# Will this change to a Trainium2 kernel pass its check?

The kernel runs 3 model parts in a row (gpt2xl, stablelm, starcoder3) on the 8 cores of one Trainium2 chip. It is written with Tile and Bass and kept as a source tree under src/, which a build step joins into one file. The check builds it, runs it in the instruction-level simulator with the race detector on, and compares the outputs with a reference. The source before the change passes.

## The change

~~~diff
--- a/src/chain.py
+++ b/src/chain.py
@@ -11,30 +11,36 @@
 FIRST, SECOND = CHUNKS
 def run(p):
     k, s, small, heads, att = p.k, p.scoped, p.small, p.heads, p.att
-    hT, vec = p.norm1.hT, p.small.first
-    own_h = p.shared.columns(FIRST, hT[0])
+    h, vec = p.norm1.columns, p.small.first
+    own_h = p.shared.columns(FIRST, p.norm1.hT)
     yield Lock(True)
-    swap = p.swap[0].exchange(side=False, more=p.shared.moves()).open()
-    p.prepare_first()
-    yield from s("qkv0", qkv.project_qk(k, FIRST, att, hT[0], heads, vec))
-    yield from s("qkv0", qkv.project_v(k, FIRST, att.v, hT[0], heads, small.value_bias))
+    p.shared.exchange.open()
+    p.shared.masks.build()
+    yield from s("qkv0", qkv.project_qk(k, FIRST, att, h, heads, vec))
+    maxima = attend.Maxima(k, heads)
+    for tile in FIRST.tiles:
+        yield from s("max0", maxima.scores(tile))
+    yield from s("qkv0", qkv.project_v(k, FIRST, att.v, h, heads, small.value_bias))
     yield from s("own0", p.shared.project(FIRST, own_h, att.shared, vec))
     yield from s("own1", p.shared.project(SECOND, p.norm1.own, att.shared, vec))
+    p.shared.exchange.send()
     yield Urgent(True)
-    yield from s("max0", attend.Maxima(k, heads).run(FIRST.tiles))
+    swap = p.swap[0].exchange().open()
+    p.pad_swaps()
+    for _ in FIRST.tiles:
+        yield from s("max0", maxima.turn())
     yield from s("mix0", attend.Mix(k, FIRST, heads, p.swap[0].sources()).run())
     p.wait_swap0 = swap.send()
     yield Lock(False)
     k.stream.issue(*p.wo.loads()[2:], after=p.wait_swap0)
+    yield Mark("swap0")
+    yield from s("own0", p.shared.attend(FIRST, p.swap[0].shared[HD:PARTS, :]))
     yield Urgent(False)
-    yield Mark("swap0")
-    yield from pause(EXCHANGE)
-    yield from s("own0", p.shared.attend(FIRST, p.swap[0].shared[HD:PARTS, :]))
+    yield from pause(0.4 * EXCHANGE)
     yield Urgent(True)
     yield from s("proj0", project(k, FIRST, p.wo, p.swap[0], p.own[0]))
     yield Mark("proj0")
-    p.small.flip()
-    p.small.rows3.rotation()
+    p.small.groups.flip()
     yield from urgent(s("ln2_0", p.norm2[0].run(p.own[0].x1, small.groups)))
     p.mlp = [mlp.Mlp(k, c, p.w, n, p.small.later) for c, n in zip(CHUNKS, p.norm2)]
     yield Mark("norm0")
--- a/src/common/exchange.py
+++ b/src/common/exchange.py
@@ -15,13 +15,13 @@
 def scatter(out, src, pattern, **sizes):
     return Move("rearrange", out, src, pattern, **sizes)
 class Exchange:
-    def __init__(self, k, moves, side=False, behind=()):
-        self.k, self.side, self.groups = k, side, [list(g) for g in (moves, behind) if g]
+    def __init__(self, k, moves, stream=None, behind=()):
+        self.k, self.stream, self.groups = k, stream, [list(g) for g in (moves, behind) if g]
     def add(self, behind):
         self.groups.append(list(behind))
     def open(self):
         outs = [m.out for g in self.groups for m in g]
-        self.block = self.k.tc.collective(replica_groups=GROUPS, shared_outs=outs, sems=len(self.groups), stream="side" if self.side else None)
+        self.block = self.k.tc.collective(replica_groups=GROUPS, shared_outs=outs, sems=len(self.groups), stream=self.stream)
         self.cc = self.block.__enter__()
         self.totals, self.left = [0] * len(self.groups), [(i, m) for i, g in enumerate(self.groups) for m in g]
         return self
@@ -40,6 +40,6 @@
     def send(self):
         self.push(len(self.left))
         return self.close()
-def exchange(k, moves, side=False):
-    return Exchange(k, moves, side).open().send()
+def exchange(k, moves, stream=None):
+    return Exchange(k, moves, stream).open().send()
 
--- a/src/common/sums.py
+++ b/src/common/sums.py
@@ -2,14 +2,14 @@
 from src.common.types import BF16, CORES, PARTS
 from src.common.weave import Lock, Until, pe
 class PartSum:
-    def __init__(self, k, name, groups, turns, width, side=False):
-        self.k, self.groups, self.turns, self.width, self.side = k, groups, turns, width, side
+    def __init__(self, k, name, groups, turns, width, stream=None):
+        self.k, self.groups, self.turns, self.width, self.stream = k, groups, turns, width, stream
         self.parts = k.arena.tile(name, [PARTS, CORES, width], BF16)
         self.exchange, self.follow, self.mark = None, [], None
     def turn_done(self, part, t):
         if t == self.turns - 2:
             yield Lock(True)
-            self.exchange = Exchange(self.k, self._moves(part), self.side, behind=self.follow).open()
+            self.exchange = Exchange(self.k, self._moves(part), self.stream, behind=self.follow).open()
             self.exchange.push(t + 1)
         elif t == self.turns - 1:
             self.exchange.push(1)
--- a/src/filler.py
+++ b/src/filler.py
@@ -9,26 +9,25 @@
 _, SECOND = CHUNKS
 def run(p):
     k, s, small, heads, att = p.k, p.scoped, p.small, p.heads, p.att
-    hT, vec = p.norm1.hT, p.small.first
+    h, vec = p.norm1.columns, p.small.first
     yield from pause(EXCHANGE)
-    p.norm1.order()
-    yield from s("qkv1", qkv.project_qk(k, SECOND, att, hT[1], heads, vec))
+    yield from s("qkv1", qkv.project_qk(k, SECOND, att, h, heads, vec))
     yield Until("swap0")
     p.prepare()
-    *down_loads, down_last = p.w.down_loads()
-    k.stream.issue(*p.w.up_loads(), down_last)
+    yield from s("order", p.norm1.order())
+    k.stream.issue(*p.w.up_loads(), *p.w.down_loads(), *p.small.later_loads())
     maxima, (t2, t3, t4, t5) = attend.Maxima(k, heads), SECOND.tiles
     yield from s("max1", maxima.run((t2, t3)))
     yield Until("proj0")
-    yield from s("qkv1", qkv.project_v(k, SECOND, att.v, hT[1], heads, small.value_bias))
+    yield from s("qkv1", qkv.project_v(k, SECOND, att.v, h, heads, small.value_bias))
     yield from s("max1", maxima.run((t4, t5)))
-    p.w.scale_bias()
     p.w2 = load2.Weights(k)
     yield Until("norm0")
-    k.stream.issue(*down_loads, after=p.norm2[0].wait)
+    p.small.flip_later()
+    p.w.scale_bias()
     yield from s("mix1", attend.Mix(k, SECOND, heads, p.swap[1].sources()).run())
     yield Lock(True)
-    wait = p.swap[1].exchange(side=True).open().send()
+    wait = p.swap[1].exchange("side").open().send()
     yield Lock(False)
     k.stream.issue(*p.w2.in_loads(), after=wait)
     yield Mark("swap1")
--- a/src/gpt2xl/attend.py
+++ b/src/gpt2xl/attend.py
@@ -3,7 +3,7 @@
 from src.gpt2xl.config import HD, OWN_HEADS, SCALE
 class Maxima:
     def __init__(self, k, heads):
-        self.k, self.heads, self.high = k, heads, {}
+        self.k, self.heads, self.high, self.waiting = k, heads, {}, []
     def scores(self, i):
         k, nc, c, heads = self.k, self.k.nc, self.k.consts, self.heads
         n, at = (i + 1) * PARTS, slice(i * PARTS, (i + 1) * PARTS)
@@ -17,12 +17,14 @@
                     nc.tensor.matmul(ps[:, b - a - PARTS : b - a], c.ident[:], c.mask_qk[:], start=False, stop=True)
                 nc.vector.tensor_reduce(high[:, h, piece : piece + 1], ps[:, : b - a], axis=ROW, op=ALU.max)
                 yield pe(b - a) + (b == n) * pe(PARTS), 0.6 * (b - a)
-        self.low = k.arena.tile("low", [PARTS, 32], BF16)
+        low = k.arena.tile("low", [PARTS, 32], BF16)
         pieces = (n - 1) // WIDE + 1
-        nc.vector.memset(self.low[:, OWN_HEADS:32], 0.0)
-        nc.vector.tensor_reduce(self.low[:, 0:OWN_HEADS], high[:, :, 0:pieces], axis=ROW, op=ALU.max, negate=True)
-    def turn(self, i, low):
+        nc.vector.memset(low[:, OWN_HEADS:32], 0.0)
+        nc.vector.tensor_reduce(low[:, 0:OWN_HEADS], high[:, :, 0:pieces], axis=ROW, op=ALU.max, negate=True)
+        self.waiting.append((i, low))
+    def turn(self):
         k, nc, heads = self.k, self.k.nc, self.heads
+        i, low = self.waiting.pop(0)
         ps = k.arena.flip()
         nc.tensor.transpose(ps[0:32, 0:PARTS], low[:], k.consts.ident[:])
         for h in range(OWN_HEADS):
@@ -33,14 +35,12 @@
                 nc.scalar.copy(out, ps[0:32, 0:PARTS])
         yield pe(PARTS), 0
     def run(self, tiles):
-        before = None
         for i in tiles:
             yield from self.scores(i)
-            if before:
-                yield from self.turn(*before)
-            before = (i, self.low)
+            if len(self.waiting) > 1:
+                yield from self.turn()
         yield 0, 1200
-        yield from self.turn(*before)
+        yield from self.turn()
 class Mix:
     def __init__(self, k, chunk, heads, send):
         self.k, self.chunk, self.heads, self.send = k, chunk, heads, send
--- a/src/gpt2xl/finish.py
+++ b/src/gpt2xl/finish.py
@@ -5,7 +5,7 @@
 class Finish:
     def __init__(self, k, chunk, own):
         self.k, self.chunk, self.own, self.every = k, chunk, own, {}
-        self.sum = PartSum(k, chunk.name("parts"), chunk.groups, chunk.turns, chunk.width, side=chunk.index == 1)
+        self.sum = PartSum(k, chunk.name("parts"), chunk.groups, chunk.turns, chunk.width, stream="side" if chunk.index else None)
         self.y = k.arena.tile(chunk.name("y0"), [PARTS, chunk.width], BF16)
     def add(self, piece=0):
         yield from self.sum.add(self.y, self.own.x1, COL, piece)
--- a/src/gpt2xl/ln1.py
+++ b/src/gpt2xl/ln1.py
@@ -13,7 +13,8 @@
         self.k, tile = k, k.arena.tile
         self.x = [tile("x", [PARTS, D], BF16) for _ in FIRST.tiles] + [tile("x_own1", [SECOND.n, D], BF16)]
         self.rows = []
-        self.hT = [tile(c.name("hT"), [PARTS, KT, c.tokens], BF16) for c in CHUNKS]
+        self.hT = tile("hT0", [PARTS, KT, FIRST.tokens], BF16)
+        self.hT1 = tile("hT1", [PARTS, KT, SECOND.tokens], BF16)
         self.own = tile("h1_own", [PARTS, KT, SECOND.n], BF16)
         self.every = tile("h1_every", [PARTS, CORES, KT, SECOND.n], BF16)
     def loads(self):
@@ -22,7 +23,7 @@
         own = x[ds(self.k.rank * SECOND.n + SECOND.start, SECOND.n), :]
         return out, Load([self.x[2]], [(self.x[2][:], own)])
     def prepare(self):
-        for t in (self.hT[0], self.own):
+        for t in (self.hT, self.own):
             self.k.nc.gpsimd.memset(t[LAST:PARTS, KT - 1, :], 0.0)
     def _stats(self, x, mv):
         v = self.k.nc.vector
@@ -73,7 +74,7 @@
                     nc.tensor.transpose(view[: rows_of(kt), i, j * PARTS : (j + 1) * PARTS], self.rows[j][:, kt * PARTS : kt * PARTS + rows_of(kt)], k.consts.ident[:])
             for i, kt in enumerate(kts):
                 r = slice(0, rows_of(kt))
-                gain, bias, out = vec.col("g_a", kt, r), vec.col("b_a", kt, r), self.hT[0][r, kt, :]
+                gain, bias, out = vec.col("g_a", kt, r), vec.col("b_a", kt, r), self.hT[r, kt, :]
                 if kt % 2:
                     nc.vector.tensor_scalar(out, view[r, i, :], gain, bias, op0=ALU.mult, op1=ALU.add)
                 else:
@@ -88,10 +89,15 @@
         temp = k.arena.tile("ln1_temp", [PARTS, full, n], F32)
         scale_shift(k, self.own[:, 0:full, :], view[:, 0:full, :], vec.cols("g_a", full), vec.cols("b_a", full), temp[:])
         nc.vector.tensor_scalar(self.own[low, full, :], view[low, full, :], vec.col("g_a", full, low), vec.col("b_a", full, low), op0=ALU.mult, op1=ALU.add)
-        self.wait = exchange(k, [gather(self.every[:].rearrange("p r k n -> p r (k n)"), self.own[:].rearrange("p k n -> p (k n)"), "R p f -> S p R f")], side=True)
+        self.wait = exchange(k, [gather(self.every[:].rearrange("p r k n -> p r (k n)"), self.own[:].rearrange("p k n -> p (k n)"), "R p f -> S p R f")], "side")
     def order(self):
-        out = self.hT[1][:].rearrange("p k (r n) -> p r k n", r=CORES)
-        half = CORES // 2
-        for r in (slice(0, half), slice(half, CORES)):
-            self.k.nc.vector.tensor_copy(out[:, r], self.every[:, r])
+        out, few = self.hT1[:].rearrange("p k (r n) -> p r k n", r=CORES), 2
+        for a in range(0, CORES, few):
+            self.k.nc.vector.tensor_copy(out[:, a : a + few], self.every[:, a : a + few])
+            yield 0, 1500
+    def columns(self, chunk, kt, tile=None):
+        if tile is None:
+            return self.every[:, :, kt, :] if chunk is SECOND else self.hT[:, kt, :]
+        at = tile * PARTS - chunk.start
+        return (self.hT1 if chunk is SECOND else self.hT)[:, kt, at : at + PARTS]
 
--- a/src/gpt2xl/plan.py
+++ b/src/gpt2xl/plan.py
@@ -17,7 +17,9 @@
         Item("ln1_temp", (KT - 1) * 64, F32, "ln1", "qkv0"),
         *[Item("ln1_" + n, w, F32, "ln1", "ln1", bufs=3) for n, w in (("bn", 24), ("mv", 3), ("newton", 4))],
         Item("ln1_sums", 2, F32, "ln1", "ln1"),
+        Item("hT0", KT * 256, BF16, "ln1", "qkv0"),
         Item("h1_every", KT * 512, BF16, "ln1", "qkv1"),
+        Item("hT1", KT * 512, BF16, "qkv0", "qkv1"),
         Item("h1_own", KT * 64, BF16, "ln1", "qkv1"),
         *[Item(n, KT * PARTS, BF16, "ln1", "qkv1") for n in ("w_q", "w_k", "w_qk")],
         *[Item(n, KT * OWN_COLS, BF16, "ln1", "qkv1") for n in ("w_v", "w_shared")],
@@ -33,8 +35,8 @@
         Item("w_up_tail", UP, BF16, "qkv0", "up1b"),
         Item("w_down_last", D, BF16, "qkv0", "down1b"),
         Item("v_ones", T // PARTS * OWN_HEADS * (HD + 2), BF16, "ln1", "att1"),
-        Item("high", 2 * OWN_HEADS, F32, "qkv1", "att1", bufs=3),
-        Item("low", 32, BF16, "qkv1", "att1", bufs=3),
+        Item("high", 2 * OWN_HEADS, F32, "qkv0", "att1", bufs=3),
+        Item("low", 32, BF16, "qkv0", "att1", bufs=3),
         Item("prob", WIDE, BF16, "qkv1", "att1", bufs=4),
         Item("rec", OWN_HEADS, F32, "qkv1", "att1", bufs=4),
         Item("mix_rows", OWN_HEADS * HD, BF16, "qkv1", "att1", bufs=4),
@@ -56,7 +58,6 @@
     x1_from, h2_from = ("up0", "up0") if c.index else (proj, norm)
     rows = [
         ("avg", PARTS, F32, "ln1", norm), ("xg_own", c.width, BF16, "ln1", proj), ("x1", c.width, F32, x1_from, end),
-        ("hT", KT * c.tokens, BF16, "ln1", "qkv0" if c.index == 0 else "qkv1"),
         ("send_pair", CORES * n, BF16, att, proj), ("send_third", CORES * n, BF16, att, proj),
         ("mix_pair", CORES * n, BF16, att, proj), ("mix_third", (CORES + 1) * n, BF16, att, proj),
         ("mix_shared", n, BF16, "ln1", proj), ("mask_own", c.tokens, BF16, "ln1", "att1"), ("own_keys", c.tokens, F32, "ln1", "ln1"),
--- a/src/gpt2xl/qkv.py
+++ b/src/gpt2xl/qkv.py
@@ -17,19 +17,18 @@
     def max_rows(self, h, count):
         first = 0 if h == 1 else HD
         return slice(first, first + count)
-def project_qk(k, chunk, w, hT, heads, vec):
+def project_qk(k, chunk, w, h, heads, vec):
     nc, n = k.nc, chunk.tokens
     q, key = heads.q, heads.k
     for weights, bias, low, high in ((w.q, "b_q", q[0][LOW], q[1][HIGH]), (w.key, "b_k", key[0][LOW], key[1][HIGH]), (w.third, "b_qk", q[2][LOW], key[2][LOW])):
         ps = k.arena.acc()
-        yield from product(k, ps[:, :n], [(weights[:, kt, :], hT[:, kt, :]) for kt in range(KT)])
+        yield from product(k, ps[:, :n], [(weights[:, kt, :], h(chunk, kt)) for kt in range(KT)])
         cols = slice(chunk.start, chunk.end)
         nc.vector.tensor_scalar(low[:, cols], ps[LOW, :n], vec.col(bias, 0, LOW), None, op0=ALU.add)
         nc.scalar.activation(high[:, cols], ps[HIGH, :n], ACT.Identity, bias=vec.col(bias, 0, HIGH))
-def project_v(k, chunk, w, hT, heads, bias, tiles=None):
-    for t in tiles or chunk.tiles:
-        at = t * PARTS - chunk.start
+def project_v(k, chunk, w, h, heads, bias):
+    for t in chunk.tiles:
         ps = k.arena.acc()
-        yield from product(k, ps[:, :OWN_COLS], [(hT[:, kt, at : at + PARTS], w[:, kt, :]) for kt in range(KT)])
+        yield from product(k, ps[:, :OWN_COLS], [(h(chunk, kt, t), w[:, kt, :]) for kt in range(KT)])
         k.nc.vector.tensor_tensor(heads.v[:, t, :, 0:HD], ps[:, :OWN_COLS].rearrange("p (h e) -> p h e", e=HD), bias[:], ALU.add)
 
--- a/src/gpt2xl/shared.py
+++ b/src/gpt2xl/shared.py
@@ -1,4 +1,4 @@
-from src.common.exchange import gather
+from src.common.exchange import Exchange, gather
 from src.common.matmul import product
 from src.common.types import ACT, ALU, BF16, CORES, F32, NEG, PARTS, ROW, WIDE, ds
 from src.common.weave import pe
@@ -37,9 +37,10 @@
         self.k = k
         tile = k.arena.tile
         self.masks = Masks(k)
+        self.q = [tile(c.name("own_q"), [HD, c.n], BF16) for c in CHUNKS]
         self.own = [tile(c.name("own_kv"), [PARTS, c.n], BF16) for c in CHUNKS]
-        self.q = [tile(c.name("own_q"), [HD, c.n], BF16) for c in CHUNKS]
         self.kv = [tile(c.name("all_kv"), [PARTS, CORES, c.n], BF16) for c in CHUNKS]
+        self.exchange = Exchange(k, [gather(kv[:], own[:], "R p n -> S p R n") for kv, own in zip(self.kv, self.own)], "keys")
         self.v = tile("shared_v", [PARTS, 6, HD], BF16)
     def columns(self, c, hT):
         out = self.k.arena.tile(c.name("own_h"), [PARTS, KT, c.n], BF16)
@@ -56,8 +57,6 @@
         ps = k.arena.acc()
         yield from product(k, ps[LOW, 0:n], [(w[:, kt, PARTS : PARTS + HD], h[:, kt, :]) for kt in range(KT)], 7)
         nc.vector.tensor_scalar(self.q[c.index][:], ps[LOW, 0:n], vec.col("b_q_shared", 0, LOW), None, op0=ALU.add)
-    def moves(self):
-        return [gather(kv[:], own[:], "R p n -> S p R n") for kv, own in zip(self.kv, self.own)]
     def attend(self, c, out):
         k, nc, n, i = self.k, self.k.nc, c.n, c.index
         ident = k.consts.ident
--- a/src/gpt2xl/swap.py
+++ b/src/gpt2xl/swap.py
@@ -17,13 +17,12 @@
         self.k.nc.gpsimd.memset(self.shared[0:1, :], 1.0)
     def sources(self):
         return [self.send_pair[:], self.send_third[:]]
-    def exchange(self, side, more=()):
+    def exchange(self, stream=None):
         return Exchange(self.k, [
             scatter(self.pair[:], self.send_pair[:], PATTERN),
             scatter(self.third[0:HD, 1 : CORES + 1, :], self.send_third[:], PATTERN),
             scatter(self.third[HD:PARTS, 0:CORES, :], self.send_third[:], PATTERN),
-            *more,
-        ], side)
+        ], stream)
     def operands(self, w):
         out = [(self.pair[:, r, :], w.pair[r // 4][:, r % 4, :]) for r in range(CORES)]
         out += [(self.third[:, 2 * j + 1, :], w.third[:, j, :]) for j in range(CORES // 2)]
--- a/src/program.py
+++ b/src/program.py
@@ -30,7 +30,7 @@
         k.stream.issue(own)
         self.att = load.Attention(k)
         self.own = [load.OwnRows(k, c) for c in CHUNKS]
-        k.stream.issue(*self.att.loads(), *small.later_loads(), *(o.load() for o in self.own))
+        k.stream.issue(*self.att.loads(), small.groups.load(), *(o.load() for o in self.own))
         norm.prepare()
         self.heads = qkv.Heads(k)
         k.consts.masks()
@@ -40,11 +40,10 @@
             norm.flip_first(small.first)
             norm.flip_own(small.first)
         self.wo = load.Out(k)
-        k.stream.issue(*self.wo.loads()[:2], after=norm.wait)
+        k.stream.issue(*self.wo.loads()[:2])
         self.shared = SharedHead(k)
         self.swap = [Swap(k, c) for c in CHUNKS]
-    def prepare_first(self):
-        self.shared.masks.build()
+    def pad_swaps(self):
         self.wo.pad()
         for s in self.swap:
             s.prepare()
--- a/src/small.py
+++ b/src/small.py
@@ -48,8 +48,9 @@
         flat = self.value_bias[:].rearrange("p h e -> p (h e)")
         return [self.first.load(), Load([self.value_bias], [(flat, own.partition_broadcast(PARTS))])]
     def later_loads(self):
-        return [self.groups.load(), self.later.load(), self.groups3.load(), self.rows3.load()]
-    def flip(self):
-        for part in (self.groups, self.later, self.groups3):
+        return [self.later.load(), self.groups3.load(), self.rows3.load()]
+    def flip_later(self):
+        for part in (self.later, self.groups3):
             part.flip()
+        self.rows3.rotation()
 
--- a/src/starcoder3/out.py
+++ b/src/starcoder3/out.py
@@ -26,7 +26,7 @@
         for c in range(4):
             cols = slice(c * OUT_COL, (c + 1) * OUT_COL)
             moves.append(gather(self.out[:, :, cols], self.y[c * SLOT : c * SLOT + B], "R p c -> S p R c"))
-        self.exchange = Exchange(k, moves, side=True)
+        self.exchange = Exchange(k, moves, "side")
     def write(self, queue):
         queue.dma_start(self.k.outs[2][:, :].rearrange("s (r c) -> s r c", r=CORES), self.out[:])
 def project(k, every, w, small, x, y):
~~~

## Review

The diff moves hT0 and hT1 in src/gpt2xl/plan.py, gives hT1 the span qkv0 to qkv1, and starts high and low at qkv0. Which bytes and phases do these items and their neighbours in the plan have?

~~~text
$ cat -n src/gpt2xl/plan.py | sed -n '1,80p'
1	from src.common.arena import Item
2	from src.common.types import BF16, CORES, F32, PARTS, WIDE
3	from src.gpt2xl.config import CHUNKS, COL, D, HD, KT, MAIN_KT, OWN_COLS, OWN_HEADS, T, UP, UP_TILES
4	def shared():
5	    out = [
6	        Item("ident", PARTS, BF16, "ln1", "end"),
7	        Item("mask_qk", PARTS, BF16, "ln1", "att1"),
8	        Item("mask_kq", PARTS, BF16, "ln1", "att1"),
9	        Item("vec_first_rows", PARTS, BF16, "ln1", "ln1"),
10	        Item("vec_first", 30, F32, "ln1", "qkv1"),
11	        Item("same32", PARTS, F32, "ln1", "qkv1"),
12	        Item("same64", PARTS, F32, "ln1", "qkv1"),
13	        Item("b_v", OWN_COLS, BF16, "ln1", "qkv1"),
14	        Item("x", D, BF16, "ln1", "ln1", bufs=2),
15	        Item("x_own1", D, BF16, "ln1", "ln1"),
16	        Item("ln1_n", D, BF16, "ln1", "qkv0", bufs=4),
17	        Item("ln1_temp", (KT - 1) * 64, F32, "ln1", "qkv0"),
18	        *[Item("ln1_" + n, w, F32, "ln1", "ln1", bufs=3) for n, w in (("bn", 24), ("mv", 3), ("newton", 4))],
19	        Item("ln1_sums", 2, F32, "ln1", "ln1"),
20	        Item("h1_every", KT * 512, BF16, "ln1", "qkv1"),
21	        Item("h1_own", KT * 64, BF16, "ln1", "qkv1"),
22	        *[Item(n, KT * PARTS, BF16, "ln1", "qkv1") for n in ("w_q", "w_k", "w_qk")],
23	        *[Item(n, KT * OWN_COLS, BF16, "ln1", "qkv1") for n in ("w_v", "w_shared")],
24	        *[Item("own_" + n, w, F32, "ln1", "qkv1") for n, w in (("ranks", 8), ("rank", 1), ("row", 1), ("step", 2))],
25	        Item("shared_v", 6 * HD, BF16, "qkv0", "att1"),
26	        Item("own_stats", 8, F32, "qkv1", "att1"),
27	        Item("own_p", 768, BF16, "qkv1", "att1"),
28	        Item("own_pt", 6 * HD, BF16, "qkv1", "att1"),
29	        Item("wo_pair0", 4 * D, BF16, "ln1", "proj1"),
30	        Item("wo_pair1", 4 * D, BF16, "ln1", "proj1"),
31	        Item("wo_third", CORES // 2 * D, BF16, "ln1", "proj1"),
32	        Item("wo_shared", D, BF16, "ln1", "proj1"),
33	        Item("w_up_tail", UP, BF16, "qkv0", "up1b"),
34	        Item("w_down_last", D, BF16, "qkv0", "down1b"),
35	        Item("v_ones", T // PARTS * OWN_HEADS * (HD + 2), BF16, "ln1", "att1"),
36	        Item("high", 2 * OWN_HEADS, F32, "qkv1", "att1", bufs=3),
37	        Item("low", 32, BF16, "qkv1", "att1", bufs=3),
38	        Item("prob", WIDE, BF16, "qkv1", "att1", bufs=4),
39	        Item("rec", OWN_HEADS, F32, "qkv1", "att1", bufs=4),
40	        Item("mix_rows", OWN_HEADS * HD, BF16, "qkv1", "att1", bufs=4),
41	        Item("ln2_m", 2, F32, "proj0", "down0", bufs=2),
42	        Item("ln2_bn", 12, F32, "proj0", "down0", bufs=2),
43	        Item("ln2", 4, F32, "proj0", "down0", bufs=2),
44	        Item("ln2_newton", 4, F32, "proj0", "down0", bufs=2),
45	        Item("ln2_rows", 2 * COL, BF16, "proj0", "down0"),
46	        Item("ln2_temp", MAIN_KT * 32, F32, "proj0", "down0"),
47	        Item("ln2_tail_temp", PARTS, F32, "proj0", "down0"),
48	    ]
49	    out += [Item(f"w_up{b}", 4 * UP, BF16, "qkv0", "up1b") for b in range(3)]
50	    out += [Item(f"w_down{i}", 2 * D, BF16, "qkv0", "down1b") for i in range(3)]
51	    return out + [Item(f"{n}{h}", T, BF16, "ln1", "att1") for n in "qk" for h in range(OWN_HEADS)]
52	LIVES = (("qkv1", "proj0", "att1", "up0", "down0", "up1"), ("att1", "proj1", "down0", "up1", "down1b", "out3"))
53	def of_chunk(c, att, proj, norm, up, down, end):
54	    n = c.n
55	    last_up = "up1b" if c.index else up
56	    x1_from, h2_from = ("up0", "up0") if c.index else (proj, norm)
57	    rows = [
58	        ("avg", PARTS, F32, "ln1", norm), ("xg_own", c.width, BF16, "ln1", proj), ("x1", c.width, F32, x1_from, end),
59	        ("hT", KT * c.tokens, BF16, "ln1", "qkv0" if c.index == 0 else "qkv1"),
60	        ("send_pair", CORES * n, BF16, att, proj), ("send_third", CORES * n, BF16, att, proj),
61	        ("mix_pair", CORES * n, BF16, att, proj), ("mix_third", (CORES + 1) * n, BF16, att, proj),
62	        ("mix_shared", n, BF16, "ln1", proj), ("mask_own", c.tokens, BF16, "ln1", "att1"), ("own_keys", c.tokens, F32, "ln1", "ln1"),
63	        ("own_query", 1, F32, "ln1", "ln1"), ("own_kv", n, BF16, "qkv0", "att1"), ("own_q", n, BF16, "qkv0", "att1"),
64	        ("all_kv", CORES * n, BF16, "qkv0", "att1"), ("own_h", KT * n, BF16, "ln1", "qkv1"), ("h2_own", MAIN_KT * n, BF16, h2_from, up),
65	        ("h2_own_tail", 4 * n, BF16, h2_from, up), ("h2", CORES * MAIN_KT * n, BF16, h2_from, last_up),
66	        ("h2_tail", CORES * n, BF16, "ln1", last_up), ("hidden", len(UP_TILES) * c.tokens, BF16, up, down),
67	        ("part", c.turns * D, BF16, "up1b" if c.index else down, end), ("y0", c.width, BF16, "up1b" if c.index else down, end),
68	        ("parts", CORES * c.width, BF16, "up1b" if c.index else down, end),
69	    ]
70	    return [Item(c.name(name), *rest) for name, *rest in rows]
71	def items():
72	    return shared() + [item for c, lives in zip(CHUNKS, LIVES) for item in of_chunk(c, *lives)]
~~~

The plan gives element counts, dtypes and phase spans but no offsets: hT1, which starts at ln1 in line 59, gets a qkv0 start in the diff, and w_up0 to w_up2 and w_down0 to w_down2 start at qkv0 too. Which lines in src define the Arena that places an Item, and the phase list?

~~~text
$ grep -rnE 'class Arena|class Item|PHASES|"max0"|"order"|"qkv0"|def scoped|def flip\(|def acc\(|stream=|"side"|class Stream' src
src/starcoder3/norm.py:32:    def flip(self, rows, small):
src/starcoder3/cache.py:19:    def flip(self, pair):
src/starcoder3/attend.py:30:def flip(k, count, p):
src/chain.py:19:    yield from s("qkv0", qkv.project_qk(k, FIRST, att, hT[0], heads, vec))
src/chain.py:20:    yield from s("qkv0", qkv.project_v(k, FIRST, att.v, hT[0], heads, small.value_bias))
src/chain.py:24:    yield from s("max0", attend.Maxima(k, heads).run(FIRST.tiles))
src/common/arena.py:4:class Item:
src/common/arena.py:34:class Arena:
src/common/arena.py:48:    def acc(self):
src/common/arena.py:50:    def flip(self, dtype=BF16):
src/common/stream.py:5:class Stream:
src/common/vectors.py:27:    def flip(self):
src/common/vectors.py:48:    def flip(self):
src/common/exchange.py:24:        self.block = self.k.tc.collective(replica_groups=GROUPS, shared_outs=outs, sems=len(self.groups), stream="side" if self.side else None)
src/small.py:52:    def flip(self):
src/phases.py:2:    "ln1", "qkv0", "qkv1", "proj0", "att1", "up0", "proj1", "down0", "up1", "gate2", "down2", "up1b", "down1a", "down1b",
src/program.py:16:    def scoped(self, name, stage):
src/gpt2xl/project.py:49:    def flip(self, rows, vec):
src/gpt2xl/plan.py:16:        Item("ln1_n", D, BF16, "ln1", "qkv0", bufs=4),
src/gpt2xl/plan.py:17:        Item("ln1_temp", (KT - 1) * 64, F32, "ln1", "qkv0"),
src/gpt2xl/plan.py:25:        Item("shared_v", 6 * HD, BF16, "qkv0", "att1"),
src/gpt2xl/plan.py:33:        Item("w_up_tail", UP, BF16, "qkv0", "up1b"),
src/gpt2xl/plan.py:34:        Item("w_down_last", D, BF16, "qkv0", "down1b"),
src/gpt2xl/plan.py:49:    out += [Item(f"w_up{b}", 4 * UP, BF16, "qkv0", "up1b") for b in range(3)]
src/gpt2xl/plan.py:50:    out += [Item(f"w_down{i}", 2 * D, BF16, "qkv0", "down1b") for i in range(3)]
src/gpt2xl/plan.py:59:        ("hT", KT * c.tokens, BF16, "ln1", "qkv0" if c.index == 0 else "qkv1"),
src/gpt2xl/plan.py:63:        ("own_query", 1, F32, "ln1", "ln1"), ("own_kv", n, BF16, "qkv0", "att1"), ("own_q", n, BF16, "qkv0", "att1"),
src/gpt2xl/plan.py:64:        ("all_kv", CORES * n, BF16, "qkv0", "att1"), ("own_h", KT * n, BF16, "ln1", "qkv1"), ("h2_own", MAIN_KT * n, BF16, h2_from, up),
src/stablelm/norm.py:37:    def flip(self, rows, small):
~~~

The grep pointed to src/common/arena.py for Item, Arena, acc and flip, src/phases.py for the phase names, and src/program.py line 16 for scoped. How does the Arena place items: one fixed offset each, or slots that wait, and how many PSUM buffers stand behind acc and flip?

~~~text
$ cat -n src/common/arena.py | sed -n '1,75p'
1	from src.common.types import BANK, BF16, F32, PARTS, size_of
2	from src.phases import INDEX
3	LIMIT = 207 * 1024
4	class Item:
5	    def __init__(self, name, elements, dtype, first, last, bufs=1):
6	        self.name, self.bufs = name, bufs
7	        self.each = (elements * size_of(dtype) + 31) // 32 * 32
8	        self.nbytes = self.each * bufs
9	        self.first, self.last = INDEX[first], INDEX[last]
10	def meet(a, b):
11	    return a.first <= b.last and b.first <= a.last
12	def first_fit(items):
13	    offsets, done, height = {}, [], 0
14	    for it in items:
15	        at = 0
16	        for other in sorted((o for o in done if meet(o, it)), key=lambda o: offsets[o.name]):
17	            if at + it.nbytes <= offsets[other.name]:
18	                break
19	            at = max(at, offsets[other.name] + other.nbytes)
20	        offsets[it.name] = at
21	        height = max(height, at + it.nbytes)
22	        done.append(it)
23	    return height, offsets
24	def place(items):
25	    tries = []
26	    for weight in (0, 1, 2, 4, 8, 16, 64):
27	        order = sorted(items, key=lambda i: (-(i.last - i.first + weight) * i.nbytes, i.name))
28	        tries.append(first_fit(order))
29	        order = sorted(items, key=lambda i: (-(i.last - i.first + 1) // (weight + 1), -i.nbytes, i.name))
30	        tries.append(first_fit(order))
31	    height, offsets = min(tries, key=lambda t: t[0])
32	    assert height <= LIMIT, f"the plan needs {height} bytes a partition"
33	    return offsets
34	class Arena:
35	    def __init__(self, tc, stack, items):
36	        self.items = {i.name: i for i in items}
37	        assert len(self.items) == len(items)
38	        self.offsets = place(items)
39	        self.pool = stack.enter_context(tc.sbuf_pool(name="arena", bufs=1))
40	        self.psum = stack.enter_context(tc.psum_pool(name="psum", bufs=2))
41	    def tile(self, name, shape, dtype):
42	        item, elements = self.items[name], 1
43	        for d in shape[1:]:
44	            elements *= d
45	        used = (elements * size_of(dtype) + 31) // 32 * 32
46	        assert used == item.each or (used < item.each and item.bufs == 1), (name, shape)
47	        return self.pool.tile(list(shape), dtype, name=name, tag=name, bufs=item.bufs, offset=self.offsets[name])
48	    def acc(self):
49	        return self.psum.tile([PARTS, BANK // 4], F32, name="acc", tag="acc", bufs=6)
50	    def flip(self, dtype=BF16):
51	        return self.psum.tile([PARTS, BANK // size_of(dtype)], dtype, name="flip" + str(size_of(dtype)), tag="flip", bufs=2)
~~~

The first grep showed scoped at line 16 of src/program.py, and the diff changes that file's setup order. Which tiles are made in what order there, and which loads stand on the stream?

~~~text
$ cat -n src/program.py | sed -n '1,80p'
1	from src.gpt2xl import load, qkv
2	from src.gpt2xl.config import CHUNKS
3	from src.gpt2xl.ln1 import Norm1
4	from src.gpt2xl.project import Norm2
5	from src.gpt2xl.shared import SharedHead
6	from src.gpt2xl.swap import Swap
7	from src.small import SmallInputs
8	from src.stablelm.finish import Finish as Finish2
9	from src.stablelm.norm import Norm as NormStable
10	from src.starcoder3 import out as out3
11	from src.starcoder3 import qkv as qkv3
12	from src.starcoder3.norm import Norm as Norm3
13	class Program:
14	    def __init__(self, k):
15	        self.k = k
16	    def scoped(self, name, stage):
17	        while True:
18	            with self.k.nc.named_scope(name):
19	                step = next(stage, None)
20	            if step is None:
21	                return
22	            yield step
23	    def start(self):
24	        k = self.k
25	        norm = self.norm1 = Norm1(k)
26	        first, own = norm.loads()
27	        k.stream.issue(*first)
28	        small = self.small = SmallInputs(k)
29	        k.stream.issue(*small.first_loads(), queue=k.nc.scalar)
30	        k.stream.issue(own)
31	        self.att = load.Attention(k)
32	        self.own = [load.OwnRows(k, c) for c in CHUNKS]
33	        k.stream.issue(*self.att.loads(), *small.later_loads(), *(o.load() for o in self.own))
34	        norm.prepare()
35	        self.heads = qkv.Heads(k)
36	        k.consts.masks()
37	        with k.nc.named_scope("ln1"):
38	            norm.normalize()
39	            small.first.flip()
40	            norm.flip_first(small.first)
41	            norm.flip_own(small.first)
42	        self.wo = load.Out(k)
43	        k.stream.issue(*self.wo.loads()[:2], after=norm.wait)
44	        self.shared = SharedHead(k)
45	        self.swap = [Swap(k, c) for c in CHUNKS]
46	    def prepare_first(self):
47	        self.shared.masks.build()
48	        self.wo.pad()
49	        for s in self.swap:
50	            s.prepare()
51	    def prepare(self):
52	        k = self.k
53	        self.norm2 = [Norm2(k, c) for c in CHUNKS]
54	        self.stable = NormStable(k)
55	        self.norm3 = Norm3(k)
56	        for n in (*self.norm2, self.stable, self.norm3):
57	            n.prepare()
58	        self.w = load.Mlp(k)
59	        self.w.pad()
60	        self.finish2 = Finish2(k)
61	        self.finish2.prepare()
62	        self.pad = qkv3.query_pad(k)
63	        self.residual3 = out3.Residual(k)
~~~

Offsets are fixed by first_fit from declared phases (arena.py lines 12-33), while Norm1 in the diff creates hT1 during ln1, before its declared qkv0 start; psum gives acc 6 buffers and flip 2. Which library lines handle a tile given an explicit offset, overlap with another tag, and release?

~~~text
$ grep -rnE 'offset: ?(int|Optional)|offset is not None|overlap|def release|def tile\(|def collective|shared_outs|stream: ' lib/concourse
(library or docs, not printed)
~~~

The library grep placed the tile signature with an offset at lib/concourse/tile_rust.pyi line 111 onward, but showed no rule for overlap and no collective signature. Which pages in docs state what a tile at a given offset waits for, and what the stream of a collective means?

~~~text
$ grep -rnE 'offset=|same bytes|bytes of (an|the) (earlier|older|other)|stream=|tc\.collective|shared_outs|collective.*(stream|order)|stream.*collective' docs
(library or docs, not printed)
~~~

The grep pointed to docs/trainium-docs/programming-models/02-tile.md lines 48-62 for offset tiles, line 87 for writes from other cores and line 329 for collectives. Does a tile on shared bytes wait from its creation or from its first write, and what do remote writers need? Lines 44-90 should state both.

~~~text
$ cat -n docs/trainium-docs/programming-models/02-tile.md | sed -n '44,90p'
(library or docs, not printed)
~~~

Line 329 of 02-tile.md speaks of collectives that share replica_groups and stream, and the diff adds a third stream named keys, whose exchange is opened and sent before swap 0 opens. Which order and semaphore rules bind open streams at once? Lines 300-345 are read for that.

~~~text
$ cat -n docs/trainium-docs/programming-models/02-tile.md | sed -n '300,345p'
(library or docs, not printed)
~~~

The page answers in line 48: for a tile placed by offset, it is the first write that waits, for the last use of the tiles written before on those bytes; so the wait of hT1 begins at order(), not in Norm1. The diff moves the loads of later, groups3 and rows3 into src/filler.py after swap0. Which plan items do they use, with which phases?

~~~text
$ grep -rnE 'later|groups3|rows3|_rows"|"_rows|_rows\b.*Item|Item\(.*_rows|VecRows|class .*Rows|INDEX|"out3"|rotation|Item\(.*(group|vec)|\.flip\(\)' src
src/starcoder3/norm.py:24:        rows = tile("n3_rows", [PARTS, COL], BF16)
src/starcoder3/norm.py:34:        ps = k.arena.flip()
src/starcoder3/norm.py:39:        scale_shift(k, self.own[:, 0:16, :], view, small.groups3.main("g_a"), small.groups3.main("b_a"), temp[:])
src/starcoder3/norm.py:41:            cols = [small.later.cols(key, BLOCKS, first=BLOCKS * g) for key in ("g_a_dup", "b_a_dup")]
src/starcoder3/plan.py:7:        Item("bias_rows", 2 * QC + 2 * KC, BF16, "ln1", "out3"),
src/starcoder3/plan.py:8:        Item("ones_row", SLOT, BF16, "ln1", "out3"),
src/starcoder3/plan.py:13:        *[Item(f"w_o3_{i}", HEADS // 2 * QC, BF16, "up1b", "out3") for i in range(2)],
src/starcoder3/plan.py:17:        Item("n3_rows", PREV // 4, BF16, "up1b", "down1b"),
src/starcoder3/plan.py:23:        Item("q_rows", CORES * QC, BF16, "down1b", "att3"),
src/starcoder3/plan.py:24:        Item("k_rows", CORES * KC, BF16, "down1b", "att3"),
src/starcoder3/plan.py:34:        Item("mix3_own", HEADS * SEQS, BF16, "down1b", "out3"),
src/starcoder3/plan.py:35:        Item("mix3_every", CORES * HEADS * SEQS, BF16, "down1b", "out3"),
src/starcoder3/plan.py:36:        Item("mix3_t", HEADS * SLOT, BF16, "out3", "out3"),
src/starcoder3/plan.py:37:        Item("x3", OUT_COL, BF16, "ln1", "out3"),
src/starcoder3/plan.py:38:        Item("y2_own", OUT_COL, BF16, "out3", "end"),
src/starcoder3/plan.py:39:        Item("y2", CORES * QC, BF16, "out3", "end"),
src/starcoder3/cache.py:23:            ps = k.arena.flip()
src/starcoder3/attend.py:35:        ps = k.arena.flip()
src/starcoder3/attend.py:74:        ps = k.arena.flip()
src/starcoder3/load.py:29:        self.bias = tile("bias_rows", [1, 2 * QC + 2 * KC], BF16)
src/starcoder3/load.py:42:    def rotation(self):
src/starcoder3/qkv.py:13:class NewRows:
src/starcoder3/qkv.py:17:        self.q = tile("q_rows", [SEQS, CORES, QC], BF16)
src/starcoder3/qkv.py:18:        self.key = tile("k_rows", [SEQS, CORES, KC], BF16)
src/starcoder3/qkv.py:40:    ps = k.arena.flip()
src/chain.py:36:    p.small.flip()
src/chain.py:37:    p.small.rows3.rotation()
src/chain.py:39:    p.mlp = [mlp.Mlp(k, c, p.w, n, p.small.later) for c, n in zip(CHUNKS, p.norm2)]
src/tail.py:18:    yield from s("qkv3", projection.run(p.w3, p.norm3.h, small.rows3))
src/tail.py:26:        qkv3.turn(k, new, small.rows3, p.pad, p.cache.keys)
src/tail.py:44:    with k.nc.named_scope("out3"):
src/tail.py:45:        out3.project(k, share.every, p.w3, small.rows3, p.residual3.x, store.y)
src/common/arena.py:2:from src.phases import INDEX
src/common/arena.py:9:        self.first, self.last = INDEX[first], INDEX[last]
src/common/order.py:3:def hold(k, later, earlier, reason):
src/common/order.py:4:    k.tc.add_manual_dep(later, earlier.ins.name, SYNC, reason=reason)
src/common/vectors.py:24:        self.raw = self.k.arena.tile(self.name + "_rows", [n, PARTS], BF16)
src/common/vectors.py:29:        ps = k.arena.flip()
src/common/vectors.py:46:        self.raw = self.k.arena.tile(self.name + "_rows", [4 * len(self.sources), self.width], BF16)
src/common/vectors.py:52:        ps = k.arena.flip()
(79 lines in all)
~~~

Those lines placed the row tiles of vectors at src/common/vectors.py 24 and 46 but did not show their phases; that stays open. The diff also moves flip of later and scale_bias behind Until norm0 in src/filler.py. What does the chain yield after Mark norm0, before it uses later or the scaled bias?

~~~text
$ cat -n src/chain.py | sed -n '30,90p'
30	    yield Mark("swap0")
31	    yield from pause(EXCHANGE)
32	    yield from s("own0", p.shared.attend(FIRST, p.swap[0].shared[HD:PARTS, :]))
33	    yield Urgent(True)
34	    yield from s("proj0", project(k, FIRST, p.wo, p.swap[0], p.own[0]))
35	    yield Mark("proj0")
36	    p.small.flip()
37	    p.small.rows3.rotation()
38	    yield from urgent(s("ln2_0", p.norm2[0].run(p.own[0].x1, small.groups)))
39	    p.mlp = [mlp.Mlp(k, c, p.w, n, p.small.later) for c, n in zip(CHUNKS, p.norm2)]
40	    yield Mark("norm0")
41	    yield from pause(EXCHANGE)
42	    yield Until("swap1")
43	    p.mlp[0].prepare()
44	    yield from s("up0", p.mlp[0].up())
45	    yield Until("proj1")
46	    finish = p.finish = Finish(k, FIRST, p.own[0])
47	    finish.sum.follow, finish.sum.mark = p.norm2[1].moves(), "rows1"
48	    yield from s("down0", p.mlp[0].down(finish.sum.turn_done))
49	    yield Mark("sum0")
50	    yield from pause(SUM)
51	    yield Urgent(True)
52	    yield from s("norm2", finish.add())
53	    yield from s("norm2", p.stable.run(finish.y, small, finish.store()))
54	    yield Urgent(False)
55	    p.w3, p.cache = load3.Weights(k), Cache(k)
56	    k.stream.issue(*p.w2.down_loads(), after=p.stable.wait)
57	    for pair in range(3):
58	        p.cache.load_keys(pair)
59	    k.stream.issue(*p.w3.in_loads())
60	    p.w2.pad()
61	    yield from s("gate2", p.mlp2.gate_up())
62	    yield Mark("gate2")
63	    yield from s("down2", p.mlp2.down(p.finish2.sum.turn_done))
64	    finish.write(k.nc.sync)
65	    p.finish2.residual(finish.rows_of_all())
66	    yield from tail.run(p)
~~~

Chain line 42 waits Until swap1, which the filler marks behind flip_later and scale_bias, so mlp.up at line 44 is traced after both. The phases of the row tiles named at vectors.py 24 and 46 are still open, as are the phases after index 13. Which Item lines hold them, and what does small.py name them?

~~~text
$ grep -rnE '"vec|"groups?[a-z0-9_]*["3]|groups3|rows3"|Item\(.*(vec|rows"|_rows|gr|rot|first)|Columns\(|Vectors\(|Groups\(|Rows\(k|"att3", "|^INDEX|super\(\).*rows|own_keys|own_query|tile\("mask|mix_third|\[HD:PARTS, CORES|\.memset\(self\.third' src
src/starcoder3/norm.py:39:        scale_shift(k, self.own[:, 0:16, :], view, small.groups3.main("g_a"), small.groups3.main("b_a"), temp[:])
src/starcoder3/plan.py:7:        Item("bias_rows", 2 * QC + 2 * KC, BF16, "ln1", "out3"),
src/starcoder3/plan.py:17:        Item("n3_rows", PREV // 4, BF16, "up1b", "down1b"),
src/starcoder3/plan.py:23:        Item("q_rows", CORES * QC, BF16, "down1b", "att3"),
src/starcoder3/plan.py:24:        Item("k_rows", CORES * KC, BF16, "down1b", "att3"),
src/tail.py:15:    new = qkv3.NewRows(k, projection.own)
src/common/consts.py:15:        self.mask_qk = k.arena.tile("mask_qk", [PARTS, PARTS], BF16)
src/common/consts.py:16:        self.mask_kq = k.arena.tile("mask_kq", [PARTS, PARTS], BF16)
src/small.py:11:        Item("vec_groups_rows", g.COL, BF16, "ln1", "att1"), Item("vec_groups", 64, F32, "ln1", "up1"),
src/small.py:12:        Item("vec_later_rows", PARTS, BF16, "ln1", "att1"), Item("vec_later", 33, F32, "ln1", "down1b"),
src/small.py:13:        Item("vec_groups3_rows", c.COL, BF16, "ln1", "att1"), Item("vec_groups3", 32, F32, "ln1", "down1b"),
src/small.py:18:        first = self.first = Vectors(k, "vec_first")
src/small.py:29:        groups = self.groups = GroupVectors(k, "vec_groups", g.COL)
src/small.py:30:        later = self.later = Vectors(k, "vec_later")
src/small.py:40:        groups3 = self.groups3 = GroupVectors(k, "vec_groups3", c.COL)
src/small.py:43:            groups3.add(key, vector[0 : c.PREV])
src/small.py:51:        return [self.groups.load(), self.later.load(), self.groups3.load(), self.rows3.load()]
src/small.py:53:        for part in (self.groups, self.later, self.groups3):
src/phases.py:3:    "qkv3", "att3", "out3", "end",
src/phases.py:5:INDEX = {name: i for i, name in enumerate(ORDER)}
src/program.py:32:        self.own = [load.OwnRows(k, c) for c in CHUNKS]
src/gpt2xl/shared.py:19:            n, keys, query = c.n, tile(c.name("own_keys"), [c.n, CORES, c.n], F32), tile(c.name("own_query"), [c.n, 1], F32)
src/gpt2xl/swap.py:13:        self.third = tile("mix_third", [PARTS, CORES + 1, n])
src/gpt2xl/plan.py:9:        Item("vec_first_rows", PARTS, BF16, "ln1", "ln1"),
src/gpt2xl/plan.py:10:        Item("vec_first", 30, F32, "ln1", "qkv1"),
src/gpt2xl/plan.py:40:        Item("mix_rows", OWN_HEADS * HD, BF16, "qkv1", "att1", bufs=4),
src/gpt2xl/plan.py:45:        Item("ln2_rows", 2 * COL, BF16, "proj0", "down0"),
src/gpt2xl/plan.py:61:        ("mix_pair", CORES * n, BF16, att, proj), ("mix_third", (CORES + 1) * n, BF16, att, proj),
src/gpt2xl/plan.py:62:        ("mix_shared", n, BF16, "ln1", proj), ("mask_own", c.tokens, BF16, "ln1", "att1"), ("own_keys", c.tokens, F32, "ln1", "ln1"),
src/gpt2xl/plan.py:63:        ("own_query", 1, F32, "ln1", "ln1"), ("own_kv", n, BF16, "qkv0", "att1"), ("own_q", n, BF16, "qkv0", "att1"),
src/stablelm/plan.py:9:        Item("n2_rows", PREV_COL, BF16, "up1", "up1"),
~~~

small.py 11-13 keep vec_later_rows and vec_groups3_rows through att1, so flip_later ahead of mix1 stays in their span. Open: own_keys, declared for ln1, is used behind the opening of all_kv; swap.prepare may touch mix_third early; products now take three-axis columns of h1_every. Which lines write own_keys and third, issue matmuls, and close the exchange?

~~~text
$ grep -rnE 'memset\(self\.(third|pair|shared|send|every|hT)|self\.third|own_keys|keys\[|keys,|query\[|def build|masks\.|class Masks|def product|start=.*stop=|self\.cc\.|wait_inc|bufs=3' src
src/starcoder3/plan.py:14:        Item("k_raw", TILES * PARTS, BF16, "up1", "down1b", bufs=3),
src/starcoder3/cache.py:27:            copy(self.keys[:, pair, a * PARTS : (a + n) * PARTS], ps[:, 0 : n * PARTS])
src/starcoder3/attend.py:12:            nc.tensor.matmul(ps[j * SLOT : (j + 1) * SLOT, 0 : b - a], pad[:, pair, :], keys[:, pair, a:b], start=True, stop=True)
src/starcoder3/attend.py:52:                nc.tensor.matmul(ps[at, 0:PARTS], pt[:, t, at], cache.values[:, pair, t, :], start=t == 0, stop=False)
src/starcoder3/attend.py:54:                nc.tensor.matmul(ps[at, 0:PARTS], pt[0:1, t, at], new.value_row(pair), start=False, stop=True)
src/starcoder3/qkv.py:51:    nc.tensor.matmul(out, small.turn[:], flat[:, :, 0:SEQS], start=True, stop=True)
src/starcoder3/qkv.py:56:    nc.vector.tensor_copy(keys[:, :, PAST : PAST + 1].rearrange("p (b g) o -> p b (g o)", g=KV), key)
src/common/sums.py:28:            nc.tensor.matmul(ps[:, 0:columns], k.consts.ident[:], self.parts[:, r, a : a + columns], start=r == 0, stop=r == CORES - 1)
src/common/groups.py:20:        nc.tensor.matmul(ps[:, 0:2], mat[:], part[:, 0:2], start=i == 0, stop=i == len(terms) - 1)
src/common/matmul.py:2:def product(k, ps, operands, grain=4):
src/common/matmul.py:5:        k.nc.tensor.matmul(ps, stationary, moving, start=i == 0, stop=i == end)
src/common/matmul.py:19:                    last = k.nc.tensor.matmul(out, stationary, moving[:, c * width : (c + 1) * width], start=i == 0, stop=i == len(terms) - 1)
src/common/exchange.py:31:            self.totals[i] += move.issue(self.cc, self.cc.sems[i])
src/common/exchange.py:35:            self.cc.wait_inc(sem, total, acquire=[m.out for m in group])
src/common/exchange.py:36:            for group, sem, total in zip(self.groups, self.cc.sems, self.totals)
src/program.py:47:        self.shared.masks.build()
src/gpt2xl/shared.py:7:class Masks:
src/gpt2xl/shared.py:11:    def build(self):
src/gpt2xl/shared.py:19:            n, keys, query = c.n, tile(c.name("own_keys"), [c.n, CORES, c.n], F32), tile(c.name("own_query"), [c.n, 1], F32)
src/gpt2xl/shared.py:22:                g.iota(keys[:, :, first : first + count], pattern=[[count, CORES], [1, count]], base=token, channel_multiplier=0, allow_small_or_imprecise_dtypes=True)
src/gpt2xl/shared.py:23:            g.tensor_scalar(mask[:], keys[:].rearrange("p r j -> p (r j)"), query[:], NEG, op0=ALU.is_gt, op1=ALU.mult)
src/gpt2xl/shared.py:27:        g.tensor_scalar(query[:], rank[0:n, :], float(n0), row[0:n, :], op0=ALU.mult, op1=ALU.add)
src/gpt2xl/shared.py:28:        g.tensor_scalar(query[:], query[:], float(t0), None, op0=ALU.add)
src/gpt2xl/shared.py:34:            g.tensor_tensor(query[:], query[:], step[0:n, 1:2], ALU.add)
src/gpt2xl/shared.py:77:            nc.tensor.matmul(ps[0:n, 0:width], self.q[i][:], flat(self.kv[j])[LOW], start=True, stop=j < i)
src/gpt2xl/shared.py:79:                nc.tensor.matmul(ps[0:n, 0:width], ident[0:n, 0:n], self.masks.tiles[i][:], start=False, stop=True)
src/gpt2xl/shared.py:103:            nc.tensor.matmul(ps[HIGH, 0:n], self.v[:, t, :], pt[:, t * n : (t + 1) * n], start=t == 0, stop=t == count - 1)
src/gpt2xl/project.py:16:                nc.tensor.matmul(ps[g * n : (g + 1) * n, 0:COL], mix, rows[:, at : at + COL], start=i == 0, stop=i == end)
src/gpt2xl/swap.py:13:        self.third = tile("mix_third", [PARTS, CORES + 1, n])
src/gpt2xl/swap.py:16:        self.k.nc.gpsimd.memset(self.shared[0:HD, :], 0.0)
src/gpt2xl/swap.py:17:        self.k.nc.gpsimd.memset(self.shared[0:1, :], 1.0)
src/gpt2xl/swap.py:23:            scatter(self.third[0:HD, 1 : CORES + 1, :], self.send_third[:], PATTERN),
src/gpt2xl/swap.py:24:            scatter(self.third[HD:PARTS, 0:CORES, :], self.send_third[:], PATTERN),
src/gpt2xl/swap.py:29:        out += [(self.third[:, 2 * j + 1, :], w.third[:, j, :]) for j in range(CORES // 2)]
src/gpt2xl/plan.py:18:        *[Item("ln1_" + n, w, F32, "ln1", "ln1", bufs=3) for n, w in (("bn", 24), ("mv", 3), ("newton", 4))],
src/gpt2xl/plan.py:36:        Item("high", 2 * OWN_HEADS, F32, "qkv1", "att1", bufs=3),
src/gpt2xl/plan.py:37:        Item("low", 32, BF16, "qkv1", "att1", bufs=3),
src/gpt2xl/plan.py:62:        ("mix_shared", n, BF16, "ln1", proj), ("mask_own", c.tokens, BF16, "ln1", "att1"), ("own_keys", c.tokens, F32, "ln1", "ln1"),
src/gpt2xl/attend.py:15:                nc.tensor.matmul(ps[:, : b - a], heads.q[h][:, at], heads.k[h][:, a:b], start=True, stop=b < n)
src/gpt2xl/attend.py:17:                    nc.tensor.matmul(ps[:, b - a - PARTS : b - a], c.ident[:], c.mask_qk[:], start=False, stop=True)
(51 lines in all)
~~~

Lines in shared.py 19-34 show that own_keys is first written in build, and swap.py 16-17 show memsets of mix_shared; the grep showed none on third. The matmul lines settle no shape rule, and the list was cut at 40 of 51 lines. Still open: offsets of all_kv against own_keys, and the keys stream. Does the changed kernel pass the check?

## Verdict

1. The change gives the shared-head exchange its own keys stream, opens swap 0 later, computes FIRST score maxima in qkv0, moves order() behind swap0 within the filler and the later vectors into the filler, and feeds SECOND q/k products from h1_every.
2. Memory: arena.py 10-23 separates items whose phases meet. The new high and low spans start at qkv0, where scores now run. hT1 is created in ln1, but 02-tile.md line 48 makes waits start at the first write, which is order() behind swap0. h1_every and hT1 both live through qkv1, so the copy cannot overlap itself.
3. Later vectors: small.py 11-13 hold their row tiles from ln1 to att1; flip_later precedes mix1. The chain waits Until swap1 (chain.py 42) before mlp.up (44), behind flip_later and scale_bias.
4. Maxima: at most two low tiles wait, against three buffers; both turns precede Mix.
5. Exchange: exchange.py 35 acquires the outputs; the diff sends keys before swap 0 opens, on different streams.
6. The heaviest risk is own_keys (ln1), first written by build after all_kv is listed as an output; bytes shared by the two are the worry. The old order also opened first, but the new offsets were not computed, so this stays open. The three-axis operand rule, rotation and stream limits are open too. These likely hold; the kernel likely passes.

Forecast: passes.

## The check

~~~text
tile_stack_gpt2xl_stablelm_starcoder3.py: 47 modules, 2133 lines
Relative error of output 0 in the simulator: 3.961e-03
Relative error of output 1 in the simulator: 5.584e-03
Relative error of output 2 in the simulator: 6.183e-03
1 passed
~~~

## What the pass rests on

The check passed with all three outputs within about 0.6 percent, so the open points held in this run; why they held is not shown. The diff moves scores of both FIRST tiles ahead of project_v. How many acc, high and low buffers does Maxima hold, and which engine first writes high, in src/gpt2xl/attend.py 1 to 45?

~~~text
$ cat -n src/gpt2xl/attend.py | sed -n '1,45p'
1	from src.common.types import ACT, ALU, BF16, CORES, F32, PARTS, ROW, WIDE
2	from src.common.weave import pe
3	from src.gpt2xl.config import HD, OWN_HEADS, SCALE
4	class Maxima:
5	    def __init__(self, k, heads):
6	        self.k, self.heads, self.high, self.waiting = k, heads, {}, []
7	    def scores(self, i):
8	        k, nc, c, heads = self.k, self.k.nc, self.k.consts, self.heads
9	        n, at = (i + 1) * PARTS, slice(i * PARTS, (i + 1) * PARTS)
10	        high = self.high[i] = k.arena.tile("high", [PARTS, OWN_HEADS, 2], F32)
11	        for h in range(OWN_HEADS):
12	            for piece, a in enumerate(range(0, n, WIDE)):
13	                b = min(a + WIDE, n)
14	                ps = k.arena.acc()
15	                nc.tensor.matmul(ps[:, : b - a], heads.q[h][:, at], heads.k[h][:, a:b], start=True, stop=b < n)
16	                if b == n:
17	                    nc.tensor.matmul(ps[:, b - a - PARTS : b - a], c.ident[:], c.mask_qk[:], start=False, stop=True)
18	                nc.vector.tensor_reduce(high[:, h, piece : piece + 1], ps[:, : b - a], axis=ROW, op=ALU.max)
19	                yield pe(b - a) + (b == n) * pe(PARTS), 0.6 * (b - a)
20	        low = k.arena.tile("low", [PARTS, 32], BF16)
21	        pieces = (n - 1) // WIDE + 1
22	        nc.vector.memset(low[:, OWN_HEADS:32], 0.0)
23	        nc.vector.tensor_reduce(low[:, 0:OWN_HEADS], high[:, :, 0:pieces], axis=ROW, op=ALU.max, negate=True)
24	        self.waiting.append((i, low))
25	    def turn(self):
26	        k, nc, heads = self.k, self.k.nc, self.heads
27	        i, low = self.waiting.pop(0)
28	        ps = k.arena.flip()
29	        nc.tensor.transpose(ps[0:32, 0:PARTS], low[:], k.consts.ident[:])
30	        for h in range(OWN_HEADS):
31	            out = heads.q[h][heads.max_rows(h, 32), i * PARTS : (i + 1) * PARTS]
32	            if h == 1:
33	                nc.vector.tensor_copy(out, ps[0:32, 0:PARTS])
34	            else:
35	                nc.scalar.copy(out, ps[0:32, 0:PARTS])
36	        yield pe(PARTS), 0
37	    def run(self, tiles):
38	        for i in tiles:
39	            yield from self.scores(i)
40	            if len(self.waiting) > 1:
41	                yield from self.turn()
42	        yield 0, 1200
43	        yield from self.turn()
44	class Mix:
45	    def __init__(self, k, chunk, heads, send):
~~~

high and low come from three slots each, and the reduces of the FIRST scores, on the vector engine, are traced before project_v on FIRST. The span start at qkv0 keeps high off hT0. Which lines in docs say how Tile treats a write onto bytes of a tile that a later-traced instruction still reads?

~~~text
$ grep -rnE '[Dd]eadlock' docs/trainium-docs/programming-models/02-tile.md
(library or docs, not printed)
~~~

src/gpt2xl/plan.py gives the spans of high, low and hT0; its text before the change and its diff are printed above. Which items end by qkv0, and so could lie under high and low if their span began at qkv1 again? The listing below is of src/gpt2xl/config.py.

~~~text
$ cat -n src/gpt2xl/config.py | sed -n '1,60p'
1	from src.common.types import ALL, CORES, PARTS
2	T, D, FF = 768, 1600, 6400
3	HEADS, HD = 25, 64
4	EPS = 1e-05
5	SCALE = 0.125
6	KT = 13
7	LAST = D - (KT - 1) * PARTS
8	OWN_HEADS = 3
9	OWN_COLS = OWN_HEADS * HD
10	SHARED = CORES * OWN_COLS
11	UP = FF // CORES
12	UP_TILES = [PARTS] * (UP // PARTS) + [UP % PARTS]
13	COL = 400
14	BLOCKS = 3
15	TAIL = COL - BLOCKS * PARTS
16	MAIN_KT = 4 * BLOCKS
17	SHARDS = {
18	    "gpt2xl_w_up": (None, ALL),
19	    "gpt2xl_b_up": (ALL,),
20	    "gpt2xl_w_down": (ALL, None),
21	}
22	class Chunk:
23	    def __init__(self, index, start, end, ranges):
24	        self.index, self.start, self.end, self.ranges = index, start, end, ranges
25	        self.tokens = end - start
26	        self.n = self.tokens // CORES
27	        self.tiles = range(start // PARTS, end // PARTS)
28	        self.groups = PARTS // self.n
29	        self.width = D // self.groups
30	        self.pieces = self.width // COL
31	        self.turns = self.n * CORES // PARTS
32	    def name(self, text):
33	        return f"{text}{self.index}"
34	CHUNKS = (
35	    Chunk(0, 0, 256, ((0, 0, 24), (24, 192, 8))),
36	    Chunk(1, 256, 768, ((0, 256, 64),)),
37	)
~~~

Line 206 of 02-tile.md names a deadlock at the compile for a manual schedule in which a pool slot is needed ahead of the instruction, on that same engine, that alone would free it. config.py holds model sizes, shards and chunks, so what lies under high stays open. Where in src/filler.py do flip_later and scale_bias stand against Mark swap1 and the later Until steps?

~~~text
$ cat -n src/filler.py | sed -n '10,60p'
10	def run(p):
11	    k, s, small, heads, att = p.k, p.scoped, p.small, p.heads, p.att
12	    h, vec = p.norm1.columns, p.small.first
13	    yield from pause(EXCHANGE)
14	    yield from s("qkv1", qkv.project_qk(k, SECOND, att, h, heads, vec))
15	    yield Until("swap0")
16	    p.prepare()
17	    yield from s("order", p.norm1.order())
18	    k.stream.issue(*p.w.up_loads(), *p.w.down_loads(), *p.small.later_loads())
19	    maxima, (t2, t3, t4, t5) = attend.Maxima(k, heads), SECOND.tiles
20	    yield from s("max1", maxima.run((t2, t3)))
21	    yield Until("proj0")
22	    yield from s("qkv1", qkv.project_v(k, SECOND, att.v, h, heads, small.value_bias))
23	    yield from s("max1", maxima.run((t4, t5)))
24	    p.w2 = load2.Weights(k)
25	    yield Until("norm0")
26	    p.small.flip_later()
27	    p.w.scale_bias()
28	    yield from s("mix1", attend.Mix(k, SECOND, heads, p.swap[1].sources()).run())
29	    yield Lock(True)
30	    wait = p.swap[1].exchange("side").open().send()
31	    yield Lock(False)
32	    k.stream.issue(*p.w2.in_loads(), after=wait)
33	    yield Mark("swap1")
34	    yield from pause(1.6 * EXCHANGE)
35	    yield Urgent(True)
36	    yield Until("own1")
37	    yield from s("proj1", project(k, SECOND, p.wo, p.swap[1], p.own[1]))
38	    yield Mark("proj1")
39	    yield from urgent(s("ln2_1", p.norm2[1].run(p.own[1].x1, small.groups, alone=False)))
40	    yield Mark("rows1")
41	    yield Until("sum0")
42	    yield from pause(1.5 * EXCHANGE)
43	    p.mlp2 = Mlp2(k, p.w2, p.stable)
44	    p.mlp2.prepare()
45	    p.mlp[1].prepare()
46	    yield from s("up1", p.mlp[1].up())
47	    yield Until("down2")
48	    finish = p.last_finish = Finish(k, SECOND, p.own[1])
49	    yield from s("down1", p.mlp[1].down(finish.sum.turn_done, scalar_only=True))
50	    yield Mark("down1")
~~~

flip_later fills the columns of later, which the chain's Mlp takes at chain.py 39. Which lines of src build those columns in vectors.py, and which read them in mlp or elsewhere, and is the tile created in the constructor or only inside flip? Does src ask for manual scheduling?

~~~text
$ grep -rnE 'manual_schedule|self\.vec\b|vec\.cols?\(|scale_bias|b_up|self\.(columns|cols|out|table|tile) =|def (flip|load|cols?|up|prepare|main)\(|later\.|arena\.tile\(self\.name' src
src/starcoder3/norm.py:13:    def prepare(self):
src/starcoder3/norm.py:32:    def flip(self, rows, small):
src/starcoder3/norm.py:41:            cols = [small.later.cols(key, BLOCKS, first=BLOCKS * g) for key in ("g_a_dup", "b_a_dup")]
src/starcoder3/cache.py:19:    def flip(self, pair):
src/starcoder3/attend.py:30:def flip(k, count, p):
src/starcoder3/load.py:33:    def load(self):
src/starcoder3/out.py:8:    def load(self, every):
src/starcoder3/out.py:24:        self.y, self.out = k.arena.tile("y2_own", [PARTS, OUT_COL], BF16), k.arena.tile("y2", [B, CORES, QC], BF16)
src/filler.py:27:    p.w.scale_bias()
src/common/arena.py:50:    def flip(self, dtype=BF16):
src/common/vectors.py:21:    def load(self):
src/common/vectors.py:24:        self.raw = self.k.arena.tile(self.name + "_rows", [n, PARTS], BF16)
src/common/vectors.py:27:    def flip(self):
src/common/vectors.py:31:        self.tile = k.arena.tile(self.name, [PARTS, n], F32)
src/common/vectors.py:33:    def col(self, key, i=0, rows=slice(0, PARTS)):
src/common/vectors.py:36:    def cols(self, key, n, rows=slice(0, PARTS), first=0):
src/common/vectors.py:45:    def load(self):
src/common/vectors.py:46:        self.raw = self.k.arena.tile(self.name + "_rows", [4 * len(self.sources), self.width], BF16)
src/common/vectors.py:48:    def flip(self):
src/common/vectors.py:51:        self.tile = k.arena.tile(self.name, [PARTS, n, count, 4], F32)
src/common/vectors.py:61:    def main(self, key):
src/common/kernel.py:13:        self.stack.enter_context(self.tc.manual_schedule())
src/small.py:31:        later.add_all("b_up", ins["gpt2xl_b_up"], g.UP)
src/small.py:37:            later.add_all(key + "_dup", vector[s.PREV : at], 3 * PARTS)
src/small.py:38:            later.add(key + "_dup16", vector[at : at + s.TAIL])
src/small.py:39:            later.add(key + "_dup48", vector[at + s.TAIL : s.D])
src/small.py:44:            later.add_all(key + "_dup", vector[c.PREV : c.D], c.D - c.PREV)
src/small.py:51:        return [self.later.load(), self.groups3.load(), self.rows3.load()]
src/build.py:158:def load(name):
src/build.py:168:def main():
src/program.py:50:    def prepare(self):
src/gpt2xl/config.py:19:    "gpt2xl_b_up": (ALL,),
src/gpt2xl/mlp.py:6:        self.k, self.chunk, self.w, self.norm, self.vec = k, chunk, w, norm, vec
src/gpt2xl/mlp.py:9:    def prepare(self):
src/gpt2xl/mlp.py:13:    def up(self):
src/gpt2xl/mlp.py:22:            nc.scalar.activation(out, source, ACT.Gelu_apprx_tanh, bias=self.vec.col("b_up", m, slice(0, size)))
src/gpt2xl/shared.py:56:        nc.vector.tensor_scalar(self.own[c.index][:], ps[:, 0:n], vec.col("b_kv"), None, op0=ALU.add)
src/gpt2xl/shared.py:59:        nc.vector.tensor_scalar(self.q[c.index][:], ps[LOW, 0:n], vec.col("b_q_shared", 0, LOW), None, op0=ALU.add)
src/gpt2xl/project.py:27:    def prepare(self):
src/gpt2xl/project.py:49:    def flip(self, rows, vec):
(56 lines in all)
~~~

kernel.py 13 asks for manual scheduling, so each engine runs in written order; the filler lines put flip_later ahead of Mark swap1, and vectors.py 31 makes the tile in flip. The span of high and low then weighs most. Does taking the qkv0 start away make the scores wait on a tile that project_v reads?

The qkv0 start of high and low keeps first_fit in arena.py 10-23 from placing them on items that end in qkv0, such as hT0. With a qkv1 start they likely land there. Under written order (kernel.py 13), the vector reduce of the first score then waits for the last read of hT0 by project_v. The six score matmuls hold the six acc slots that only those reduces free, and project_v stands behind them and needs a slot. Neither side can move, so the build should report a deadlock.

~~~diff
--- a/src/gpt2xl/plan.py
+++ b/src/gpt2xl/plan.py
@@ -35,8 +35,8 @@
         Item("w_up_tail", UP, BF16, "qkv0", "up1b"),
         Item("w_down_last", D, BF16, "qkv0", "down1b"),
         Item("v_ones", T // PARTS * OWN_HEADS * (HD + 2), BF16, "ln1", "att1"),
-        Item("high", 2 * OWN_HEADS, F32, "qkv0", "att1", bufs=3),
-        Item("low", 32, BF16, "qkv0", "att1", bufs=3),
+        Item("high", 2 * OWN_HEADS, F32, "qkv1", "att1", bufs=3),
+        Item("low", 32, BF16, "qkv1", "att1", bufs=3),
         Item("prob", WIDE, BF16, "qkv1", "att1", bufs=4),
         Item("rec", OWN_HEADS, F32, "qkv1", "att1", bufs=4),
         Item("mix_rows", OWN_HEADS * HD, BF16, "qkv1", "att1", bufs=4),
~~~

The build should stop with a deadlock from Tile's scheduler: the vector engine's write of high likely waits for project_v to finish reading hT0, while project_v waits for an acc slot. If high and low start at qkv0, the kernel passes.

~~~text
tile_stack_gpt2xl_stablelm_starcoder3.py: 47 modules, 2133 lines
E   concourse.bass_interp.DeadlockException: Deadlock detected!
E   Tile high_520 (needed by I-524, InstTensorReduce from src/gpt2xl/attend.py:18) is waiting for a slot of tag 'high' (without tag= or offset=, a tile's tag is its name) of pool 'arena' (bufs=3); live tiles on the bytes of that tag's free slots: hT0_110.
E   Tile acc_560 (needed by I-561, InstMatmult from src/common/matmul.py:5) is waiting for a slot of tag 'acc' (without tag= or offset=, a tile's tag is its name) of pool 'psum' (bufs=6); all of that tag's slots are held by acc_521, acc_526, acc_531, acc_541, acc_546, acc_551.
E   If the tiles on a line above must be live at the same time, raise bufs= for their tag or give some of them another tag.
E   If tiles on the same bytes must be live at the same time, give one of them other bytes, for example with offset= or a larger ring window.
Core 0 deadlocked waiting for tile slot high_520 (space=SB, bytes=4096, tag=Some("high_arena_95")) in I-524
Core 0 deadlocked waiting for tile slot acc_560 (space=PSUM, bytes=262144, tag=Some("acc_psum_98")) in I-561
(cores stuck: [0]; every core's waits and its program are in check.log)
1 failed
~~~

## Why

In the changed kernel, src/chain.py traces the FIRST scores ahead of project_v, which reads hT0. The plan starts high and low at qkv0, so first_fit in src/common/arena.py keeps both off hT0, which lives through qkv0. That kernel passed. With both spans back at qkv1, Tile's scheduler reported a deadlock at the build: the reduce that writes high (attend.py 18) waited for bytes where hT0 was live, while a product matmul waited for an acc slot and all six were held. That run moved both items and its message names high, so low is not isolated; nor are the keys stream and the deferred loads. Across these versions, a qkv1 start for high and low held with project_v on FIRST traced before the scores and failed with it after them, where a qkv0 start held.

Read before the verdict: src/gpt2xl/plan.py:1-80, src/common/arena.py:1-75, src/program.py:1-80, docs/trainium-docs/programming-models/02-tile.md:44-90, docs/trainium-docs/programming-models/02-tile.md:300-345, src/chain.py:30-90.
